# Will this change to a Trainium2 kernel pass its check?

The kernel runs 3 model parts in a row (qwen306, citri, f5) on the 8 cores of one Trainium2 chip. It is written with Tile and Bass and kept as a source tree under src/, which a build step joins into one file. The check builds it, runs it in the instruction-level simulator with the race detector on, and compares the outputs with a reference. The source before the change passes.

## The change

~~~diff
--- a/src/qwen306/attn.py
+++ b/src/qwen306/attn.py
@@ -14,11 +14,13 @@
     top = stat[:, N_MAX + h : N_MAX + h + 1]
     softmax.row_max(nc, top, ps[:, :end])
     nc.vector.tensor_scalar(k.sb("q.diag", j % 2)[:, h, :], k.consts.ident[:], top, None, ALU.mult)
+def next_bank(k):
+    k.turn_st += 1
+    return B_ST[k.turn_st % len(B_ST)]
 def weigh(k, j, g):
     nc, qkt, pt = k.nc, k.sb("q.qkt"), k.sb("q.pt", j % 2)
     n = min(2, j + 1 - g)
-    ps = k.bank(B_ST[(k.turn_st) % len(B_ST)], [P, n, HEADS, P], F32, "st")
-    k.turn_st += 1
+    ps = k.bank(next_bank(k), [P, n, HEADS, P], F32, "st")
     for i in range(n):
         key = g + i
         nc.tensor.matmul(ps[:, i], lhsT=qkt[:, 2, key * P : (key + 1) * P], rhs=qkt[:, 0:2, j * P : (j + 1) * P], start=True, stop=False)
--- a/src/qwen306/boot.py
+++ b/src/qwen306/boot.py
@@ -12,11 +12,12 @@
     for n, _, _ in WEIGHTS:
         w = k.sb(f"q.w{n}")
         burst(k, f"w{n}", [(w, w[:], k.ins[f"qwen306_w_{n}"][:, :].rearrange("(p k) c -> p k c", k=KT))])
+def load_gains(k):
+    rows = k.sb("q.rows")
+    burst(k, "gains", [(rows, rows[:, at : at + size], k.ins[f"qwen306_{n}"][:].unsqueeze(0)) for n, at, size in GAINS], k.nc.scalar)
 def load_tables(k):
-    raw, rows = k.sb("q.raw"), k.sb("q.rows")
-    moves = [(rows, rows[:, at : at + size], k.ins[f"qwen306_{n}"][:].unsqueeze(0)) for n, at, size in GAINS]
-    moves += [(raw, raw[:, i, :, :], k.ins[f"qwen306_{n}"][:, :].rearrange("(p r) c -> p r c", p=P)) for i, n in enumerate(("cos", "sin"))]
-    burst(k, "tables", moves)
+    raw = k.sb("q.raw")
+    burst(k, "tables", [(raw, raw[:, i, :, :], k.ins[f"qwen306_{n}"][:, :].rearrange("(p r) c -> p r c", p=P)) for i, n in enumerate(("cos", "sin"))])
 def load_own(k, pid):
     nc, x, own = k.nc, k.ins["qwen306_x"], k.sb("q.own")
     nc.sync.dma_start(own[:LEN_B, :], x[bass.ds(pid * LEN_B + FIRST_B, LEN_B), :])
--- a/src/qwen306/pipeline.py
+++ b/src/qwen306/pipeline.py
@@ -2,49 +2,53 @@
 from src.common.types import ENG
 from src.qwen306 import attn, boot, proj, qkv
 from src.qwen306.config import B_EARLY, B_GRAM, B_QKV, B_TURN, B_XT, HEADS, TILES
-AHEAD = 4
+AHEAD = 3
 def prologue(k):
     warm.hold(k, B_TURN, 6)
+    qkv.turn_x(k, 0, B_XT[0])
+    qkv.row_scale(k, 0, B_GRAM)
+    warm.hold(k, B_TURN, 8)
+    boot.spread_gains(k)
+    boot.fold_gain(k)
+    qkv.scale_rows(k, 0, qkv.project(k, 0, B_EARLY[0]))
+    qkv.turn_x(k, 1, B_XT[1])
+    qkv.row_scale(k, 1, B_GRAM)
+    boot.turn_rows(k)
+    ps = qkv.project(k, 1, B_EARLY[2])
+    boot.turn_columns(k)
+    qkv.scale_rows(k, 1, ps)
+    qkv.turn_x(k, 2, B_XT[2])
+    qkv.row_scale(k, 2, B_GRAM)
+    qkv.turn_x(k, 3, B_XT[0])
+    qkv.scale_rows(k, 2, qkv.project(k, 2, B_EARLY[0]))
+    qkv.row_scale(k, 3, B_GRAM)
+    qkv.turn_x(k, 4, B_XT[1])
     for j in range(2):
-        qkv.turn_x(k, j, B_XT[j])
-        qkv.row_scale(k, j, B_GRAM)
-    boot.spread_gains(k)
-    boot.turn_rows(k)
-    boot.fold_gain(k)
-    for j in range(AHEAD):
-        ps = qkv.project(k, j, B_EARLY[0])
-        if j == 0:
-            boot.turn_columns(k)
-        qkv.scale_rows(k, j, ps)
-        qkv.turn_x(k, j + 2, B_XT[j % 3])
-        if j + 2 <= AHEAD:
-            qkv.row_scale(k, j + 2, B_GRAM)
-        if j >= 2:
-            qkv.rope(k, j - 2)
-            qkv.turn_qk(k, j - 2)
+        qkv.rope(k, j)
+        qkv.turn_qk(k, j)
     for h in range(HEADS):
         attn.scores(k, 0, h)
 def step(k, j):
-    ahead = j + 1 < TILES
-    if ahead:
+    groups = list(range(0, j + 1, 2))
+    if j + 1 < TILES:
         attn.scores(k, j + 1, 0)
-    if j + 2 < TILES:
-        qkv.rope(k, j + 2)
-    groups = list(range(0, j + 1, 2))
     for g in groups[:2]:
         attn.weigh(k, j, g)
-    if ahead:
+    if j + 1 < TILES:
         attn.scores(k, j + 1, 1)
     for g in groups[2:]:
         attn.weigh(k, j, g)
+    if j:
+        attn.turn_mix(k, j - 1)
+    ps = qkv.project(k, j + AHEAD, B_QKV) if j + AHEAD < TILES else None
     if j + 2 < TILES:
+        qkv.rope(k, j + 2)
         qkv.turn_qk(k, j + 2)
+    if ps:
+        qkv.scale_rows(k, j + AHEAD, ps)
     attn.mix(k, j)
-    if j + AHEAD < TILES:
-        qkv.scale_rows(k, j + AHEAD, qkv.project(k, j + AHEAD, B_QKV))
-    attn.turn_mix(k, j)
     if j + AHEAD + 1 < TILES:
-        qkv.row_scale(k, j + AHEAD + 1, B_QKV)
+        qkv.row_scale(k, j + AHEAD + 1, attn.next_bank(k))
     if j + AHEAD + 2 < TILES:
         qkv.turn_x(k, j + AHEAD + 2, B_TURN)
 def run(k):
@@ -55,8 +59,9 @@
     with k.tc.manual_schedule(engines={ENG.PE, ENG.Activation, ENG.DVE}):
         for j in range(TILES):
             step(k, j)
-            if j == 2:
+            if j == 3:
                 proj.send_early(k, x)
+        attn.turn_mix(k, TILES - 1)
     proj.send_late(k, x)
     warm.hold(k, B_QKV, 14)
     x.close()
--- a/src/schedule.py
+++ b/src/schedule.py
@@ -62,10 +62,11 @@
     with k.tc.manual_schedule(engines={ENG.SP, ENG.Pool, ENG.DVE}):
         warm.start(k)
         k.consts = consts.Consts(k)
+        q_boot.load_gains(k)
         q_boot.load_x(k, range(1))
+        q_boot.load_weights(k)
+        q_boot.load_x(k, range(1, 2))
         q_boot.load_tables(k)
-        q_boot.load_x(k, range(1, 2))
-        q_boot.load_weights(k)
         q_boot.load_x(k, range(2, q_config.TILES))
         for j in range(q_config.TILES):
             k.nc.gpsimd.memset(k.sb("q.qkv", j)[:, 512:513], 1.0)
~~~

## Review

The diff reorders the prologue and step loop in src/qwen306/pipeline.py, lowers AHEAD to 3 and moves attn.turn_mix one step later. Which calls surround these hunks, and where do send_early and send_late stand relative to the scheduled blocks?

~~~text
$ cat -n src/qwen306/pipeline.py | sed -n '1,70p'
1	from src.common import warm
2	from src.common.types import ENG
3	from src.qwen306 import attn, boot, proj, qkv
4	from src.qwen306.config import B_EARLY, B_GRAM, B_QKV, B_TURN, B_XT, HEADS, TILES
5	AHEAD = 4
6	def prologue(k):
7	    warm.hold(k, B_TURN, 6)
8	    for j in range(2):
9	        qkv.turn_x(k, j, B_XT[j])
10	        qkv.row_scale(k, j, B_GRAM)
11	    boot.spread_gains(k)
12	    boot.turn_rows(k)
13	    boot.fold_gain(k)
14	    for j in range(AHEAD):
15	        ps = qkv.project(k, j, B_EARLY[0])
16	        if j == 0:
17	            boot.turn_columns(k)
18	        qkv.scale_rows(k, j, ps)
19	        qkv.turn_x(k, j + 2, B_XT[j % 3])
20	        if j + 2 <= AHEAD:
21	            qkv.row_scale(k, j + 2, B_GRAM)
22	        if j >= 2:
23	            qkv.rope(k, j - 2)
24	            qkv.turn_qk(k, j - 2)
25	    for h in range(HEADS):
26	        attn.scores(k, 0, h)
27	def step(k, j):
28	    ahead = j + 1 < TILES
29	    if ahead:
30	        attn.scores(k, j + 1, 0)
31	    if j + 2 < TILES:
32	        qkv.rope(k, j + 2)
33	    groups = list(range(0, j + 1, 2))
34	    for g in groups[:2]:
35	        attn.weigh(k, j, g)
36	    if ahead:
37	        attn.scores(k, j + 1, 1)
38	    for g in groups[2:]:
39	        attn.weigh(k, j, g)
40	    if j + 2 < TILES:
41	        qkv.turn_qk(k, j + 2)
42	    attn.mix(k, j)
43	    if j + AHEAD < TILES:
44	        qkv.scale_rows(k, j + AHEAD, qkv.project(k, j + AHEAD, B_QKV))
45	    attn.turn_mix(k, j)
46	    if j + AHEAD + 1 < TILES:
47	        qkv.row_scale(k, j + AHEAD + 1, B_QKV)
48	    if j + AHEAD + 2 < TILES:
49	        qkv.turn_x(k, j + AHEAD + 2, B_TURN)
50	def run(k):
51	    k.turn_st = 0
52	    with k.tc.manual_schedule(engines={ENG.PE, ENG.Activation, ENG.DVE, ENG.Pool}):
53	        prologue(k)
54	    x = proj.open_exchange(k)
55	    with k.tc.manual_schedule(engines={ENG.PE, ENG.Activation, ENG.DVE}):
56	        for j in range(TILES):
57	            step(k, j)
58	            if j == 2:
59	                proj.send_early(k, x)
60	    proj.send_late(k, x)
61	    warm.hold(k, B_QKV, 14)
62	    x.close()
~~~

Lines 57-62 answer the question: send_early follows step 2 and send_late follows the block; in the changed file turn_mix(2) runs inside step 3, and send_early follows it. Line 59 calls proj.send_early with x; which tiles do the senders in src/qwen306/proj.py use?

~~~text
$ cat -n src/qwen306/proj.py | sed -n '1,70p'
1	from src.common.exchange import Exchange
2	from src.common.matmul import accumulate, flip
3	from src.common.norms import inv_sqrt, mean_square
4	from src.common.types import ALU, F32, P
5	from src.qwen306.config import B_H2, B_PROJ, EPS, FIRST_B, KT, LEN_B, WIDTH
6	WORD = "R p h (S t) -> S p (R h) t"
7	def open_exchange(k):
8	    every = k.sb("q.mixall")
9	    return Exchange(k, "mix", [every[:, :, LEN_B:], every[:, :, :LEN_B]])
10	def send_early(k, x):
11	    x.send(k.sb("q.mix")[:, :, :FIRST_B], scatter=WORD)
12	def send_late(k, x):
13	    x.send(k.sb("q.mix")[:, :, FIRST_B:], scatter=WORD)
14	def project(k):
15	    nc, every, x1 = k.nc, k.sb("q.mixall"), k.sb("q.x1")
16	    ps = k.bank(B_PROJ, [P, WIDTH], F32, "wo")
17	    for n in range(2):
18	        col = slice(512 * n, 512 * n + 512)
19	        accumulate(nc, ps[:, col], [(every[:, c, :], k.stream.take(f"q.wo{c // 4}")[:, c % 4, col]) for c in range(16)])
20	        nc.vector.tensor_tensor(x1[:, col], ps[:, col], k.sb("q.own")[:, col], ALU.add)
21	    for i in range(4):
22	        k.stream.done(f"q.wo{i}")
23	def norm(k):
24	    nc, x1, h2, stat = k.nc, k.sb("q.x1"), k.sb("q.h2"), k.sb("q.stat2")
25	    mean_square(nc, stat[:, 0:1], x1[:], WIDTH, k.sb("q.waste")[:])
26	    inv_sqrt(k, stat[:, 1:2], stat[:, 0:1], EPS)
27	    nc.vector.tensor_scalar(h2[:], x1[:], stat[:, 1:2], None, ALU.mult)
28	    ps = flip(k, B_H2, [h2[:, i * P : (i + 1) * P] for i in range(KT)], P, "h2t")
29	    for i in range(KT):
30	        nc.vector.tensor_scalar(k.sb("q.h2t")[:, i, :], ps[:, i, :], k.vec.col("qwen306_g_m", i), None, ALU.mult)
~~~

The surrounding calls in src/qwen306/pipeline.py are printed above, and attn.turn_mix, attn.weigh and attn.mix are among them. The diff adds next_bank to src/qwen306/attn.py; which banks, buffers and engines do these functions use?

~~~text
$ cat -n src/qwen306/attn.py | sed -n '1,70p'
1	from src.common import softmax
2	from src.common.types import ACT, ALU, F32, P
3	from src.qwen306.config import B_PV, B_S, B_ST, B_TURN, HEAD, HEADS
4	N_MAX, N_INV = 8, 10
5	def scores(k, j, h):
6	    nc, qkt, stat, end = k.nc, k.sb("q.qkt"), k.sb("q.stat", j), (j + 1) * P
7	    one = end <= 512
8	    ps = k.bank(B_S + h if one else B_S, [P, 512 if one else 1024], F32, "s")
9	    query = qkt[:, h, j * P : end]
10	    for c in range(0, end, 512):
11	        e = min(end, c + 512)
12	        nc.tensor.matmul(ps[:, c:e], lhsT=query, rhs=qkt[:, 2, c:e], start=True, stop=e < end)
13	    nc.tensor.matmul(ps[:, j * P : end], lhsT=k.consts.ident[:], rhs=k.consts.causal[:], start=False, stop=True)
14	    top = stat[:, N_MAX + h : N_MAX + h + 1]
15	    softmax.row_max(nc, top, ps[:, :end])
16	    nc.vector.tensor_scalar(k.sb("q.diag", j % 2)[:, h, :], k.consts.ident[:], top, None, ALU.mult)
17	def weigh(k, j, g):
18	    nc, qkt, pt = k.nc, k.sb("q.qkt"), k.sb("q.pt", j % 2)
19	    n = min(2, j + 1 - g)
20	    ps = k.bank(B_ST[(k.turn_st) % len(B_ST)], [P, n, HEADS, P], F32, "st")
21	    k.turn_st += 1
22	    for i in range(n):
23	        key = g + i
24	        nc.tensor.matmul(ps[:, i], lhsT=qkt[:, 2, key * P : (key + 1) * P], rhs=qkt[:, 0:2, j * P : (j + 1) * P], start=True, stop=False)
25	        if key == j:
26	            nc.tensor.matmul(ps[:, i], lhsT=k.consts.ident[:], rhs=k.consts.causal_t[:], start=False, stop=False)
27	        nc.tensor.matmul(ps[:, i], lhsT=k.consts.ones[:], rhs=k.sb("q.diag", j % 2)[:], start=False, stop=True)
28	    nc.scalar.activation(pt[:, g : g + n], ps[:], ACT.Exp)
29	def mix(k, j):
30	    nc, pt, stat, out = k.nc, k.sb("q.pt", j % 2), k.sb("q.stat", j), k.sb("q.mixrow", j % 2)
31	    ps = k.bank(B_PV, [P, HEADS, HEAD + 1], F32, "pv")
32	    for h in range(HEADS):
33	        for i in range(j + 1):
34	            nc.tensor.matmul(ps[:, h, :], lhsT=pt[:, i, h, :], rhs=k.sb("q.qkv", i)[:, 384:513], start=i == 0, stop=i == j)
35	    inv = stat[:, N_INV : N_INV + HEADS]
36	    nc.vector.reciprocal(inv, ps[:, :, HEAD])
37	    for h in range(HEADS):
38	        nc.scalar.activation(out[:, h, :], ps[:, h, :HEAD], ACT.Copy, scale=inv[:, h : h + 1])
39	def turn_mix(k, j):
40	    nc, row = k.nc, k.sb("q.mixrow", j % 2)
41	    ps = k.bank(B_TURN, [P, HEADS, P], k.sb("q.mixrow").dtype, "mixt")
42	    for h in range(HEADS):
43	        nc.tensor.transpose(ps[:, h, :], row[:, h, :], k.consts.ident[:])
44	    nc.vector.tensor_copy(k.sb("q.mix")[:, :, j * P : (j + 1) * P], ps[:])
~~~

The senders in src/qwen306/proj.py move q.mix up to FIRST_B and from it; src/qwen306/attn.py puts scores on B_S + h if one else B_S, weigh on B_ST, mix on B_PV and turn_mix on B_TURN. FIRST_B and all banks come from the config import; where do they lie?

~~~text
$ cat -n src/qwen306/config.py | sed -n '1,70p'
1	NAME = "qwen306"
2	TOKENS, WIDTH, HIDDEN = 1024, 1024, 3072
3	HEADS, HEAD = 2, 128
4	TILES, KT = TOKENS // 128, WIDTH // 128
5	FIRST_B, LEN_B, LEN_A = 384, 80, 48
6	SCALE, EPS = 0.088388348, 1e-6
7	COLS = ("core_a", "core_b", "hbm")
8	SHARDS = {"qwen306_w_q": (None, COLS), "qwen306_w_k": (None, COLS), "qwen306_w_v": (None, COLS)}
9	B_S, B_ST, B_PV, B_QKV, B_TURN = 0, (2, 3, 4), 5, 6, 7
10	B_XT, B_EARLY, B_GRAM = (2, 3, 4), (6, 0, 1), 5
11	B_PROJ, B_H2, B_GATE, B_UP, B_HID, B_DOWN = 6, 4, (0, 2), (1, 3), (4, 5), 6
12	VECTORS = [("qwen306_g_m", 8)]
~~~

Line 5 to 16 of src/qwen306/attn.py show that scores takes one or two banks. The pipeline hunk passes bank numbers into qkv calls; which tiles do qkv.turn_x, row_scale, project, scale_rows, rope and turn_qk use, and on which engines?

~~~text
$ cat -n src/qwen306/qkv.py | sed -n '1,75p'
1	from src.common.matmul import accumulate, flip
2	from src.common.norms import inv_sqrt, mean_square
3	from src.common.types import ACT, ALU, F32, P
4	from src.qwen306.config import B_TURN, EPS, HEAD, KT, WIDTH
5	S_MS, S_R, H_MS, H_R = 0, 1, 2, 5
6	def row_scale(k, j, bank):
7	    nc, stat, xt = k.nc, k.sb("q.stat", j), k.sb("q.xt", j)
8	    ps = k.bank(bank, [P, P], F32, "gram")
9	    accumulate(nc, ps[:], [(xt[:, i, :], xt[:, i, :]) for i in range(KT)])
10	    square = stat[:, S_MS : S_MS + 1]
11	    nc.vector.scalar_tensor_tensor(k.sb("q.waste")[:, :P], ps[:], 1.0 / WIDTH, k.consts.ident[:], ALU.mult, ALU.mult, accum_out=square)
12	    inv_sqrt(k, stat[:, S_R : S_R + 1], square, EPS)
13	def turn_x(k, j, bank):
14	    x = k.sb("q.x", j)[:].rearrange("t (p i) -> t i p", i=KT)
15	    ps = flip(k, bank, [x[:, i, :] for i in range(KT)], P, "xt")
16	    k.nc.vector.tensor_copy(k.sb("q.xt", j)[:], ps[:])
17	def project(k, j, bank):
18	    xt, w = k.sb("q.xt", j), k.sb("q.wqkv")
19	    ps = k.bank(bank, [P, 512], F32, "qkv")
20	    accumulate(k.nc, ps[:], [(xt[:, i, :], w[:, i, :]) for i in range(KT)])
21	    return ps
22	def scale_rows(k, j, ps):
23	    stat, qkv = k.sb("q.stat", j), k.sb("q.qkv", j)
24	    k.nc.scalar.activation(qkv[:, :512], ps[:], ACT.Copy, scale=stat[:, S_R : S_R + 1])
25	    for h in range(3):
26	        mean_square(k.nc, stat[:, H_MS + h : H_MS + h + 1], qkv[:, h * HEAD : (h + 1) * HEAD], HEAD, k.sb("q.waste")[:, :HEAD])
27	    inv_sqrt(k, stat[:, H_R : H_R + 3], stat[:, H_MS : H_MS + 3], EPS)
28	def rope(k, j):
29	    nc, stat, qkv, gain, trig = k.nc, k.sb("q.stat", j), k.sb("q.qkv", j), k.sb("q.gain"), k.sb("q.trig")
30	    work, out = k.sb("q.rope", j % 2), k.sb("q.roped", j % 2)
31	    for h in range(3):
32	        part = slice(h * HEAD, (h + 1) * HEAD)
33	        nc.vector.scalar_tensor_tensor(work[:, 0, part], qkv[:, part], stat[:, H_R + h : H_R + h + 1], gain[:, h, :], ALU.mult, ALU.mult)
34	    halves = lambda ap: ap.rearrange("p (h s c) -> p h s c", h=3, s=2)
35	    src, straight, cross, turned = (halves(ap) for ap in (work[:, 0, :], work[:, 1, :], work[:, 2, :], out[:]))
36	    cos, sin = (trig[:, j, i, :].unsqueeze(1).to_broadcast([P, 3, 64]) for i in range(2))
37	    for s, op in ((0, ALU.subtract), (1, ALU.add)):
38	        nc.vector.tensor_tensor(straight[:, :, s, :], src[:, :, s, :], cos, ALU.mult)
39	        nc.vector.tensor_tensor(cross[:, :, s, :], src[:, :, 1 - s, :], sin, ALU.mult)
40	        nc.vector.tensor_tensor(turned[:, :, s, :], straight[:, :, s, :], cross[:, :, s, :], op)
41	def turn_qk(k, j):
42	    out = k.sb("q.roped", j % 2)
43	    ps = flip(k, B_TURN, [out[:, h * HEAD : (h + 1) * HEAD] for h in range(3)], P, "qkt")
44	    k.nc.scalar.activation(k.sb("q.qkt")[:, :, j * P : (j + 1) * P], ps[:], ACT.Copy)
~~~

Line 41 of src/qwen306/attn.py puts the transpose of turn_mix on B_TURN. The boot hunk splits the gain loads from load_tables, and the first pipeline hunk reorders spread_gains, fold_gain and turn_rows; what do these functions read and write?

~~~text
$ cat -n src/qwen306/boot.py | sed -n '1,75p'
1	import concourse.bass as bass
2	from src.common.matmul import accumulate
3	from src.common.stream import burst
4	from src.common.types import ACT, ALU, BF16, F32, P
5	from src.qwen306.config import B_EARLY, FIRST_B, HEAD, KT, LEN_A, LEN_B, SCALE, TILES
6	GAINS = (("g_a", 0, 1024), ("g_qn", 1024, HEAD), ("g_kn", 1024 + HEAD, HEAD))
7	WEIGHTS = (("q", 0, 256), ("k", 256, 384), ("v", 384, 512))
8	def load_x(k, tiles):
9	    for j in tiles:
10	        burst(k, f"x{j}", [(k.sb("q.x", j), k.sb("q.x", j)[:], k.ins["qwen306_x"][j * P : (j + 1) * P, :])])
11	def load_weights(k):
12	    for n, _, _ in WEIGHTS:
13	        w = k.sb(f"q.w{n}")
14	        burst(k, f"w{n}", [(w, w[:], k.ins[f"qwen306_w_{n}"][:, :].rearrange("(p k) c -> p k c", k=KT))])
15	def load_tables(k):
16	    raw, rows = k.sb("q.raw"), k.sb("q.rows")
17	    moves = [(rows, rows[:, at : at + size], k.ins[f"qwen306_{n}"][:].unsqueeze(0)) for n, at, size in GAINS]
18	    moves += [(raw, raw[:, i, :, :], k.ins[f"qwen306_{n}"][:, :].rearrange("(p r) c -> p r c", p=P)) for i, n in enumerate(("cos", "sin"))]
19	    burst(k, "tables", moves)
20	def load_own(k, pid):
21	    nc, x, own = k.nc, k.ins["qwen306_x"], k.sb("q.own")
22	    nc.sync.dma_start(own[:LEN_B, :], x[bass.ds(pid * LEN_B + FIRST_B, LEN_B), :])
23	    nc.sync.dma_start(own[LEN_B:, :], x[bass.ds(pid * LEN_A, LEN_A), :])
24	def spread_gains(k):
25	    nc, rows, ga, gain, ones = k.nc, k.sb("q.rows"), k.sb("q.ga"), k.sb("q.gain"), k.consts.ones
26	    ps = k.bank(B_EARLY[1], [P, 512], F32, "gains")
27	    by_tile = rows[:, : KT * P].rearrange("o (p k) -> o k p", k=KT)
28	    for i in range(KT):
29	        accumulate(nc, ps[:, 256 + i : 257 + i], [(by_tile[:, i, :], ones[0:1, 0:1])])
30	    accumulate(nc, ps[:, :256], [(ones[0:1, :], rows[:, KT * P :])])
31	    nc.vector.tensor_copy(ga[:], ps[:, 256 : 256 + KT])
32	    for h, (source, scale) in enumerate(((0, SCALE), (0, SCALE), (1, 1.0))):
33	        nc.scalar.activation(gain[:, h, :], ps[:, source * HEAD : (source + 1) * HEAD], ACT.Copy, scale=scale)
34	def fold_gain(k):
35	    w, ga = k.sb("q.wqkv"), k.sb("q.ga")
36	    for i in range(KT):
37	        g = ga[:, i : i + 1]
38	        for n, lo, hi in WEIGHTS:
39	            if n == "v":
40	                k.nc.scalar.activation(w[:, i, lo:hi], k.sb(f"q.w{n}")[:, i, :], ACT.Copy, scale=g)
41	            else:
42	                k.nc.vector.tensor_scalar(w[:, i, lo:hi], k.sb(f"q.w{n}")[:, i, :], g, None, ALU.mult)
43	def turn_rows(k):
44	    nc, raw, flat = k.nc, k.sb("q.raw"), k.sb("q.flat")
45	    ps = k.bank(B_EARLY[2], [P, 8, P], BF16, "trig")
46	    for r in range(8):
47	        for i in range(2):
48	            nc.tensor.transpose(ps[64 * i : 64 * i + 64, r, :], raw[:, i, r, :], k.consts.ident[:])
49	    nc.scalar.activation(flat[:].rearrange("q (p r) -> q p r", r=8), ps[:].rearrange("q r p -> q p r"), ACT.Copy)
50	def turn_columns(k):
51	    nc, flat, trig = k.nc, k.sb("q.flat"), k.sb("q.trig")
52	    ps = k.bank(B_EARLY[1], [P, TILES, P], BF16, "trig2")
53	    for j in range(TILES):
54	        nc.tensor.transpose(ps[:, j, :], flat[:, j * P : (j + 1) * P], k.consts.ident[:])
55	    nc.scalar.activation(trig[:], ps[:].rearrange("p j (i c) -> p j i c", i=2), ACT.Copy)
~~~

The printed qkv and boot functions close the tile order: project, scale_rows, rope and turn_qk keep their producers earlier. Still open are memory placement of q. tiles, k.bank, burst with an engine argument, and warm.hold. Where are burst, bank, hold and the q. tiles defined or placed?

~~~text
$ grep -rnE 'def (burst|bank|hold|sb|flip|send|inv_sqrt|mean_square|accumulate|close|start)\b|q\.(rows|raw|flat|mixrow|mix|gain|xt|roped|waste)"[,:] ?[^)]*\[|"?(rows|raw|flat|mixrow|mixall|roped|waste|ga|trig)"?[,:=(]' src
src/citri/squeeze.py:12:def send(k, b, x, y):
src/citri/squeeze.py:28:    nc.vector.tensor_scalar(pool[:SQUEEZE, 6:7], ps[:SQUEEZE, 0:1], k.vec.col(name("b_sq", b), rows=SQUEEZE), 0.0, ALU.add, ALU.max)
src/citri/plan.py:25:    p.add("c.y1rows", [OWN, WIDTH], BF16, "f_in", "f_attn")
src/citri/out.py:9:    rows, own, out = k.sb("c.y1rows"), k.sb("f.own"), []
src/citri/out.py:22:    rows, every = k.sb("c.y1rows"), k.sb("c.y1all")
src/citri/out.py:26:    every, rows, out = k.sb("c.y1all"), k.sb("c.y1rows"), k.outs[1]
src/citri/entry.py:37:    left, right = neighbours(k, flat, 0)
src/qwen306/boot.py:16:    raw, rows = k.sb("q.raw"), k.sb("q.rows")
src/qwen306/boot.py:17:    moves = [(rows, rows[:, at : at + size], k.ins[f"qwen306_{n}"][:].unsqueeze(0)) for n, at, size in GAINS]
src/qwen306/boot.py:18:    moves += [(raw, raw[:, i, :, :], k.ins[f"qwen306_{n}"][:, :].rearrange("(p r) c -> p r c", p=P)) for i, n in enumerate(("cos", "sin"))]
src/qwen306/boot.py:25:    nc, rows, ga, gain, ones = k.nc, k.sb("q.rows"), k.sb("q.ga"), k.sb("q.gain"), k.consts.ones
src/qwen306/boot.py:43:def turn_rows(k):
src/qwen306/boot.py:44:    nc, raw, flat = k.nc, k.sb("q.raw"), k.sb("q.flat")
src/qwen306/boot.py:51:    nc, flat, trig = k.nc, k.sb("q.flat"), k.sb("q.trig")
src/qwen306/attn.py:30:    nc, pt, stat, out = k.nc, k.sb("q.pt", j % 2), k.sb("q.stat", j), k.sb("q.mixrow", j % 2)
src/qwen306/attn.py:40:    nc, row = k.nc, k.sb("q.mixrow", j % 2)
src/qwen306/plan.py:7:    p.add("q.xt", [P, KT, P], BF16, a, z, copies=TILES)
src/qwen306/plan.py:11:    p.add("q.rows", [1, 1280], BF16, a)
src/qwen306/plan.py:12:    p.add("q.ga", [P, KT], F32, a)
src/qwen306/plan.py:13:    p.add("q.raw", [P, 2, 8, 64], BF16, a)
src/qwen306/plan.py:14:    p.add("q.flat", [P, TOKENS], BF16, a)
src/qwen306/plan.py:15:    p.add("q.trig", [P, TILES, 2, 64], BF16, a, z)
src/qwen306/plan.py:16:    p.add("q.gain", [P, 3, HEAD], BF16, a, z)
src/qwen306/plan.py:18:    p.add("q.waste", [P, WIDTH], BF16, a, "q_proj")
src/qwen306/plan.py:21:    p.add("q.roped", [P, 384], BF16, a, z, copies=2)
src/qwen306/plan.py:25:    p.add("q.mixrow", [P, HEADS, HEAD], BF16, b, z, copies=2)
src/qwen306/plan.py:26:    p.add("q.mix", [P, HEADS, TOKENS], BF16, b, z)
src/qwen306/plan.py:27:    p.add("q.mixall", [P, 16, P], BF16, b, "q_proj")
src/qwen306/qkv.py:22:def scale_rows(k, j, ps):
src/qwen306/qkv.py:30:    work, out = k.sb("q.rope", j % 2), k.sb("q.roped", j % 2)
src/qwen306/qkv.py:42:    out = k.sb("q.roped", j % 2)
src/qwen306/out.py:5:def send(k, x):
src/qwen306/pipeline.py:12:    boot.turn_rows(k)
src/qwen306/pipeline.py:18:        qkv.scale_rows(k, j, ps)
src/qwen306/pipeline.py:44:        qkv.scale_rows(k, j + AHEAD, qkv.project(k, j + AHEAD, B_QKV))
src/common/warm.py:5:def start(k):
src/common/warm.py:7:def hold(k, bank, count, after=None):
src/common/ctx.py:5:    def sb(self, name, copy=0):
src/common/ctx.py:7:    def bank(self, first, shape, dtype, name="ps"):
src/common/arena.py:65:    def bank(self, first, shape, dtype, name):
(69 lines in all)
~~~

Config line 9 gives B_QKV as bank 6 and B_ST as banks 2, 3 and 4. The last hunk reorders the loads in src/schedule.py and adds load_gains; what stands before and after these calls, and which engines are ordered there?

~~~text
$ cat -n src/schedule.py | sed -n '20,99p'
20	from src.f5 import qkv as f_qkv
21	from src.f5 import rows as f_rows
22	from src.qwen306 import boot as q_boot
23	from src.qwen306 import config as q_config
24	from src.qwen306 import ffn as q_ffn
25	from src.qwen306 import out as q_out
26	from src.qwen306 import pipeline as q_pipeline
27	from src.qwen306 import plan as q_plan
28	from src.qwen306 import proj as q_proj
29	STAGES = ("q_boot", "q_attn", "q_proj", "q_ffn", "c_0", "c_1", "f_in", "f_attn", "f_proj", "f_ffn", "f_out")
30	def make_sheets():
31	    one, two = vectors.Sheet("one", "q_proj"), vectors.Sheet("two", "q_ffn")
32	    for v, n in q_config.VECTORS:
33	        one.add(v, n)
34	    for b, sheet in enumerate((one, two)):
35	        for what, n in c_config.VECTORS:
36	            sheet.add(c_config.name(what, b), n)
37	    for v, n in f_config.VECTORS:
38	        two.add(v, n)
39	    return [one, two]
40	def make_plan(sheets):
41	    p = Plan(STAGES)
42	    first, last = STAGES[0], STAGES[-1]
43	    consts.plan(p, first, last)
44	    vectors.plan(p, sheets, "q_proj", last)
45	    stream.plan(p, first, "q_proj", last)
46	    warm.plan(p, first, last)
47	    q_plan.buffers(p)
48	    c_plan.buffers(p)
49	    f_plan.buffers(p)
50	    p.pack()
51	    return p
52	def run(tc, ins, outs):
53	    k = Ctx(tc, ins, outs)
54	    k.sheets = sheets = make_sheets()
55	    with tc.sbuf_pool(name="arena", bufs=1) as sbuf, tc.psum_pool(name="banks", bufs=1) as psum:
56	        k.arena = Arena(make_plan(sheets), sbuf, psum)
57	        k.vec = vectors.Vectors(k, sheets)
58	        k.stream = stream.Stream(k, q_plan.loads() + f_plan.mod_loads() + c_plan.loads() + f_plan.loads())
59	        boot(k)
60	        f5(k, citri(k, qwen(k)))
61	def boot(k):
62	    with k.tc.manual_schedule(engines={ENG.SP, ENG.Pool, ENG.DVE}):
63	        warm.start(k)
64	        k.consts = consts.Consts(k)
65	        q_boot.load_x(k, range(1))
66	        q_boot.load_tables(k)
67	        q_boot.load_x(k, range(1, 2))
68	        q_boot.load_weights(k)
69	        q_boot.load_x(k, range(2, q_config.TILES))
70	        for j in range(q_config.TILES):
71	            k.nc.gpsimd.memset(k.sb("q.qkv", j)[:, 512:513], 1.0)
72	        k.stream.fill(stream.SLOTS)
73	        k.pid_sync = k.nc.sync.partition_id()
74	        q_boot.load_own(k, k.pid_sync)
75	        k.pid_vector = k.nc.vector.partition_id()
76	def qwen(k):
77	    q_pipeline.run(k)
78	    for s in k.sheets:
79	        k.vec.clear(s)
80	        stream.burst(k, s.name, k.vec.moves(s))
81	    stream.burst(k, "small", c_entry.small_moves(k, 0) + c_entry.small_moves(k, 1) + f_mod.small_moves(k))
82	    k.stream.grow()
83	    x = c_entry.open_exchange(k)
84	    k.vec.turn(k.sheets[0], q_config.B_H2)
85	    q_proj.project(k)
86	    q_proj.norm(k)
87	    k.vec.turn(k.sheets[1], q_config.B_HID[0])
88	    for j in range(6):
89	        if j == 5:
90	            k.stream.eager = False
91	        q_ffn.block(k, j)
92	        if j in (1, 3):
93	            c_entry.make_taps(k, j // 2)
94	    k.stream.top_up(2, None)
95	    q_ffn.down(k)
96	    return x
97	def citri(k, x):
98	    c_entry.enter(k, x)
99	    f_mod.modulate(k, x)
~~~

The grep pointed to src/qwen306/plan.py lines 7 to 27, where q.rows, q.raw and q.flat live in one stage a and q.mixrow and q.mix start at b. Which stages do q.x, q.qkt, q.pt, q.wq and q.diag span?

~~~text
$ cat -n src/qwen306/plan.py | sed -n '1,60p'
1	from src.common.stream import Load
2	from src.common.types import BF16, F32, P
3	from src.qwen306.config import HEAD, HEADS, KT, TILES, TOKENS, WIDTH
4	def buffers(p):
5	    a, b, z = "q_boot", "q_attn", "q_attn"
6	    p.add("q.x", [P, WIDTH], BF16, a, z, copies=TILES)
7	    p.add("q.xt", [P, KT, P], BF16, a, z, copies=TILES)
8	    p.add("q.wqkv", [P, KT, 512], BF16, a, z)
9	    for n, cols in (("q", 256), ("k", 128), ("v", 128)):
10	        p.add(f"q.w{n}", [P, KT, cols], BF16, a)
11	    p.add("q.rows", [1, 1280], BF16, a)
12	    p.add("q.ga", [P, KT], F32, a)
13	    p.add("q.raw", [P, 2, 8, 64], BF16, a)
14	    p.add("q.flat", [P, TOKENS], BF16, a)
15	    p.add("q.trig", [P, TILES, 2, 64], BF16, a, z)
16	    p.add("q.gain", [P, 3, HEAD], BF16, a, z)
17	    p.add("q.stat", [P, 16], F32, a, z, copies=TILES)
18	    p.add("q.waste", [P, WIDTH], BF16, a, "q_proj")
19	    p.add("q.qkv", [P, 528], BF16, a, z, copies=TILES)
20	    p.add("q.rope", [P, 3, 384], BF16, a, z, copies=2)
21	    p.add("q.roped", [P, 384], BF16, a, z, copies=2)
22	    p.add("q.qkt", [P, 3, TOKENS], BF16, b, z)
23	    p.add("q.diag", [P, HEADS, P], BF16, b, z, copies=2)
24	    p.add("q.pt", [P, TILES, HEADS, P], BF16, b, z, copies=2)
25	    p.add("q.mixrow", [P, HEADS, HEAD], BF16, b, z, copies=2)
26	    p.add("q.mix", [P, HEADS, TOKENS], BF16, b, z)
27	    p.add("q.mixall", [P, 16, P], BF16, b, "q_proj")
28	    p.add("q.own", [P, WIDTH], BF16, a, "q_proj")
29	    p.add("q.x1", [P, WIDTH], F32, "q_proj", "q_ffn")
30	    p.add("q.stat2", [P, 4], F32, "q_proj")
31	    p.add("q.h2", [P, WIDTH], BF16, "q_proj")
32	    p.add("q.h2t", [P, KT, P], BF16, "q_proj", "q_ffn")
33	    p.add("q.act", [P, 512], BF16, "q_ffn", copies=2)
34	    p.add("q.hid", [P, 512], BF16, "q_ffn", copies=2)
35	    p.add("q.hidt", [P, 24, P], BF16, "q_ffn")
36	    p.add("q.y0", [P, WIDTH], BF16, "q_ffn", "c_0")
37	    p.add("q.y0all", [P, 8, WIDTH], BF16, "q_ffn", "c_1")
38	def loads():
39	    out = [Load(f"q.wo{i}", "qwen306_w_o", (512 * i, 512 * i + 512), (0, WIDTH)) for i in range(4)]
40	    for j in range(3):
41	        for w in ("gate", "up"):
42	            out += [Load(f"q.{w}{j}{half}", f"qwen306_w_{w}", (512 * half, 512 * half + 512), (1024 * j, 1024 * j + 1024)) for half in range(2)]
43	    out += [Load(f"q.down{i}", "qwen306_w_down", (512 * i, 512 * i + 512), (0, WIDTH)) for i in range(6)]
44	    return out
~~~

The grep also pointed to src/common/arena.py line 65 for bank. How does the arena hand out banks and overlapping tiles?

~~~text
$ cat -n src/common/arena.py | sed -n '1,80p'
1	from src.common.types import BANK, P, row_bytes
2	ALIGN = 32
3	SBUF_LIMIT = 207 * 1024
4	class Buffer:
5	    def __init__(self, name, shape, dtype, first, last, copies):
6	        self.name, self.shape, self.dtype = name, list(shape), dtype
7	        self.first, self.last, self.copies = first, last, copies
8	        self.each = -(-row_bytes(shape, dtype) // ALIGN) * ALIGN
9	        self.offset = None
10	    @property
11	    def total(self):
12	        return self.each * self.copies
13	class Plan:
14	    def __init__(self, stages):
15	        self.stages = {s: i for i, s in enumerate(stages)}
16	        self.buffers = {}
17	    def add(self, name, shape, dtype, first, last=None, copies=1):
18	        assert name not in self.buffers, name
19	        a, b = self.stages[first], self.stages[last or first]
20	        assert a <= b, (name, first, last)
21	        self.buffers[name] = Buffer(name, shape, dtype, a, b, copies)
22	    def pack(self):
23	        items = list(self.buffers.values())
24	        span = lambda b: b.last - b.first
25	        orders = [
26	            lambda b: (-span(b), b.first, -b.total),
27	            lambda b: (-b.total, b.first),
28	            lambda b: (-b.total * (span(b) + 1), b.first),
29	            lambda b: (b.first, -span(b), -b.total),
30	        ]
31	        best = min((self.fit(sorted(items, key=o)) for o in orders), key=lambda m: m[0])
32	        assert best[0] <= SBUF_LIMIT, f"{best[0]} bytes of a partition; live at once: {self.floor()}"
33	        for b in items:
34	            b.offset = best[1][b.name]
35	        return best[0]
36	    def fit(self, items):
37	        at, placed = {}, []
38	        for b in items:
39	            live = sorted((at[o.name], at[o.name] + o.total) for o in placed if o.first <= b.last and b.first <= o.last)
40	            pos = 0
41	            for lo, hi in live:
42	                if pos + b.total <= lo:
43	                    break
44	                pos = max(pos, hi)
45	            at[b.name] = pos
46	            placed.append(b)
47	        return max(at[b.name] + b.total for b in items), at
48	    def floor(self):
49	        return {s: sum(b.total for b in self.buffers.values() if b.first <= i <= b.last) for s, i in self.stages.items()}
50	class Arena:
51	    def __init__(self, plan, sbuf, psum):
52	        self.plan, self.sbuf, self.psum = plan, sbuf, psum
53	        self.live, self.count = {}, 0
54	    def tile(self, name, copy=0):
55	        if (name, copy) not in self.live:
56	            self.live[name, copy] = self.fresh(name, copy)
57	        return self.live[name, copy]
58	    def fresh(self, name, copy=0, shape=None, dtype=None):
59	        b = self.plan.buffers[name]
60	        self.count += 1
61	        shape, dtype = list(shape or b.shape), dtype or b.dtype
62	        assert row_bytes(shape, dtype) <= b.each, name
63	        label = f"{name}_{copy}_{self.count}".replace(".", "_")
64	        return self.sbuf.tile(shape, dtype, name=label, tag=label, offset=b.offset + (copy % b.copies) * b.each)
65	    def bank(self, first, shape, dtype, name):
66	        self.count += 1
67	        label = f"{name}_{self.count}".replace(".", "_")
68	        assert first * BANK + row_bytes(shape, dtype) <= 8 * BANK and shape[0] <= P, label
69	        return self.psum.tile(list(shape), dtype, name=label, tag=label, offset=first * BANK)
~~~

src/schedule.py lines 61-75 order SP, Pool and DVE by hand in boot, and line 80 names stream.burst. Which semaphore, count and queue does burst use, and what does its fourth argument change?

~~~text
$ cat -n src/common/stream.py | sed -n '1,80p'
1	from src.common.order import wait_for
2	from src.common.types import BF16, P, row_bytes
3	SLOT = 8192
4	SLOTS, MORE = 12, 4
5	def plan(p, first, grown, last):
6	    p.add("ring", [P, SLOT // 2], BF16, first, last, copies=SLOTS)
7	    p.add("ring.more", [P, SLOT // 2], BF16, grown, last, copies=MORE)
8	class Part:
9	    def __init__(self, source, rows, cols, at=0):
10	        self.source, self.rows, self.cols, self.at = source, rows, cols, at
11	class Load:
12	    def __init__(self, name, source=None, rows=None, cols=None, parts=None):
13	        self.name, self.parts = name, parts or [Part(source, rows, cols)]
14	        rows = self.parts[0].rows
15	        self.shape = [P, (rows[1] - rows[0]) // P, sum(p.cols[1] - p.cols[0] for p in self.parts)]
16	        assert row_bytes(self.shape, BF16) <= SLOT, name
17	    def moves(self, tile, ins):
18	        for p in self.parts:
19	            (r0, r1), (c0, c1) = p.rows, p.cols
20	            yield tile[:, :, p.at : p.at + c1 - c0], ins[p.source][r0:r1, c0:c1].rearrange("(k p) c -> p k c", p=P)
21	class Stream:
22	    def __init__(self, k, loads):
23	        self.k, self.loads, self.next, self.freed, self.eager, self.slots = k, loads, 0, 0, True, SLOTS
24	        self.tiles = {}
25	        self.sems = [k.tc.alloc_semaphore(f"ring{i}") for i in range(SLOTS + MORE)]
26	    def fill(self, count, after=None):
27	        for _ in range(min(count, len(self.loads) - self.next)):
28	            n, load = self.next, self.loads[self.next]
29	            slot = n % (SLOTS + MORE)
30	            assert n - self.freed < self.slots, load.name
31	            home = ("ring", slot) if slot < SLOTS else ("ring.more", slot - SLOTS)
32	            t = self.k.arena.fresh(*home, load.shape)
33	            with self.k.tc.tile_critical(name=f"load_{load.name}", done={(self.sems[slot], 16 * len(load.parts)): [t]}) as section:
34	                for dst, src in load.moves(t, self.k.ins):
35	                    self.k.nc.sync.dma_start(dst, src).then_inc(self.sems[slot], 16)
36	            if after is not None:
37	                wait_for(self.k, section, after, "the wires carry an exchange until then")
38	                after = None
39	            self.tiles[load.name] = t
40	            self.next += 1
41	    def take(self, name):
42	        return self.tiles[name]
43	    def done(self, name):
44	        assert self.loads[self.freed].name == name, f"{name} is used out of order"
45	        self.freed += 1
46	        if self.eager:
47	            self.fill(1)
48	    def top_up(self, count, after):
49	        self.fill(min(count, self.freed + self.slots - self.next), after)
50	    def grow(self):
51	        self.slots += MORE
52	        self.top_up(MORE, None)
53	def burst(k, name, moves, engine=None):
54	    sem, tiles = k.tc.alloc_semaphore(f"burst_{name}"), []
55	    for t, _, _ in moves:
56	        if not any(t is u for u in tiles):
57	            tiles.append(t)
58	    with k.tc.tile_critical(name=f"burst_{name}", done={(sem, 16 * len(moves)): tiles}):
59	        for _, dst, src in moves:
60	            (engine or k.nc.sync).dma_start(dst, src).then_inc(sem, 16)
~~~

Arena tiles share bytes by stage, and bank tiles carry explicit offsets; burst allocates its own semaphore per name and its fourth argument only picks the DMA engine. src/qwen306/proj.py line 1 imports Exchange. Which semaphores does send use, and does its position between steps matter?

~~~text
$ cat -n src/common/exchange.py | sed -n '1,75p'
1	from concourse.libnrt import ArmIdentity, get_dma_mask_from_physical, logical_to_physical_core_id
2	from src.common.types import CORES, ENG
3	ALL = [list(range(CORES))]
4	NODE = 128
5	class Exchange:
6	    def __init__(self, k, name, outs):
7	        self.k, self.name, self.outs = k, name, outs
8	        self.flow = k.tc.collective(replica_groups=ALL, shared_outs=outs, sems=len(outs))
9	        self.handle = self.flow.__enter__()
10	        self.due, self.sent = {}, 0
11	    def send(self, in_, gather=None, scatter=None):
12	        i, self.sent = self.sent, self.sent + 1
13	        word = {"repeat": gather} if gather else {"rearrange": scatter}
14	        self.due[i] = self.handle.remote_dma_broadcast_einops(self.outs[i], in_, remote_sem=self.handle.sems[i], **word)
15	    def deliver(self, moves):
16	        i, self.sent = self.sent, self.sent + 1
17	        sem, out = self.handle.sems[i], self.outs[i]
18	        for arm in self.k.tc.SwitchCoreId([ENG.Pool], n=NODE):
19	            me, first = arm.logical % CORES, arm.logical - arm.logical % CORES
20	            place = [int(logical_to_physical_core_id(first + r)) for r in range(CORES)]
21	            if not moves[me]:
22	                self.handle.wait_entry_barrier(synchronizes=[out])
23	            for rank, dst, src in moves[me]:
24	                at, wires = ArmIdentity(place[rank], n=NODE).pa, get_dma_mask_from_physical(int(arm), place[rank])
25	                self.handle.remote_dma(dst, src, remote_sem=sem, pid=at.pnc, routing_id=at.rid, dma_engine_mask=wires)
26	            due = sum(get_dma_mask_from_physical(place[r], int(arm)).bit_count() for r in range(CORES) for m in moves[r] if m[0] == me)
27	            if due:
28	                self.handle.wait_inc(sem, due, acquire=[out])
29	    def receive(self, i, hold=False):
30	        self.handle.wait_inc(self.handle.sems[i], self.due.pop(i), acquire=[self.outs[i]], block_collective=hold)
31	    def close(self):
32	        for i in sorted(self.due):
33	            self.receive(i)
34	        self.flow.__exit__(None, None, None)
~~~

src/common/exchange.py shows that send takes the next output and its own semaphore by count, so the order early then late decides the pairing, and the changed run keeps it. The number of available semaphores, the ACT queue placement and the inside of Tile were not read. Does the check pass with these left open?

## Verdict

1. The change lowers AHEAD to 3, reorders the prologue, delays turn_mix by one step, moves a row_scale to a B_ST bank and splits the gain load.
2. Early send: it reads q.mix below FIRST_B = 384, three tiles of 128 (config.py:5, proj.py:11). turn_mix(2) runs in step 3 and send_early follows that step; turn_mix of the last tile precedes send_late. Exchange lines 12-14 keep one semaphore and output per send.
3. q.mixrow has two copies (plan.py:25). turn_mix(j-1) reads its copy in step j, before mix(j+1) writes it in step j+1.
4. Coverage: project covers 0-2 then j+3, row_scale 0-3 then j+4, turn_x 0-4 then j+5; each precedes its reader.
5. Banks: project(1) holds bank 1 while turn_columns takes bank 0; in a step, project holds bank 6 while turn_qk takes bank 7. row_scale on bank 2, 3 or 4 follows all weigh calls of its step and the counter moves on. No held tile is used after its bank is retaken.
6. SBUF: q.rows, q.raw and q.flat end in q_boot (plan.py:11-14); their last uses precede q.qkt in the prologue.
7. Gains: burst allocates its own semaphore and counts 16 per move (stream.py:53-60). Placement on the ACT queue, which boot does not order by hand, and the semaphore supply stay open; both are likely harmless.

Forecast: passes.

## The check

~~~text
tile_stack_qwen306_citri_f5.py: 41 modules, 1387 lines
Relative error of output 0 in the simulator: 3.323e-03
Relative error of output 1 in the simulator: 3.894e-03
Relative error of output 2 in the simulator: 4.717e-03
1 passed
~~~

## What the pass rests on

The changed kernel passed, so the points left open, the semaphore supply and the ACT queue placement, did no harm in this run. The diff delays turn_mix by one step and moves proj.send_early from step 2 to step 3. Does the kernel fail when only that send returns to step 2?

The condition j == 3 in run of src/qwen306/pipeline.py places send_early after step 3, in which turn_mix(2) writes columns 256 to 383 of q.mix. The send reads columns 0 to 383. With j == 2 the send is issued after step 2, where turn_mix has run only for tiles 0 and 1. The call of turn_mix(2) comes in step 3, after the send in program order, so the last 128 columns are sent before their write. The read should be reported as of bytes not written through q.mix.

~~~diff
--- a/src/qwen306/pipeline.py
+++ b/src/qwen306/pipeline.py
@@ -59,7 +59,7 @@
     with k.tc.manual_schedule(engines={ENG.PE, ENG.Activation, ENG.DVE}):
         for j in range(TILES):
             step(k, j)
-            if j == 3:
+            if j == 2:
                 proj.send_early(k, x)
         attn.turn_mix(k, TILES - 1)
     proj.send_late(k, x)
~~~

Bad read: the early send reads q.mix columns 256 to 383 before turn_mix(2) writes them, and the simulator should report uninitialized or potentially conflicting bytes of q.mix.

~~~text
tile_stack_qwen306_citri_f5.py: 41 modules, 1387 lines
E   concourse.bass_interp.WorkerFailure: Worker process crashed during simulation: 3 (exit code 1), 4 (exit code 1)
E   Worker 3 raised RuntimeError: Attempt to read data for sbuf tensor q_mix_0_104_671 (id: 76) accessed memory that's partially uninitialized [len(self.mem_ids) = 205]
E   caused by RuntimeError: in instruction I-823: OpDebugInfo(OpDebugInfoData { op_name: None, tensorizer_id: None, filename: Some("tile_stack_qwen306_citri_f5.py"), lineno: Some(233), bass_funcname: Some("common_exchange__Exchange.send"), kernel_name: Some("test_tile_stack_qwen306_citri_f5:timed_kernel"), 
E   (The other workers' errors are in this exception's `raised`, and on stderr.)
1 failed
~~~

## Why

The change moves turn_mix one step later, so turn_mix(2) writes columns 256 to 383 of q.mix in step 3 of src/qwen306/pipeline.py. The changed source calls send_early after step 3; send_early in src/qwen306/proj.py reads q.mix below FIRST_B = 384. It passed. With only the condition for send_early set back to j == 2, the simulator failed in Exchange.send with a read of q_mix that was "partially uninitialized". The runs do not isolate the gain load on nc.scalar, the bank given by next_bank, or the new prologue order. In these runs the early send held where the turn_mix calls of all three tiles it covers came earlier in program order, as in the source before the change, and failed where the third came after it.

Read before the verdict: src/qwen306/pipeline.py:1-70, src/qwen306/proj.py:1-70, src/qwen306/attn.py:1-70, src/qwen306/config.py:1-70, src/qwen306/qkv.py:1-75, src/qwen306/boot.py:1-75, src/schedule.py:20-99, src/qwen306/plan.py:1-60, src/common/arena.py:1-80, src/common/stream.py:1-80, src/common/exchange.py:1-75.
